# Will this change to a Trainium2 kernel pass its check?

The kernel runs 3 model parts in a row (llama1b, internvit, internlm) on the 8 cores of one Trainium2 chip. It is written with Tile and Bass and kept as a source tree under src/, which a build step joins into one file. The check builds it, runs it in the instruction-level simulator with the race detector on, and compares the outputs with a reference. The source before the change passes.

## The change

~~~diff
--- a/src/common/attention.py
+++ b/src/common/attention.py
@@ -27,7 +27,7 @@
         for a, _ in blocks(keys, P):
             flip(kit, ps[:, a : a + P], item["p"][:, a : a + P])
         item["pT"] = kit.arena.get(self.prefix + ".pT", [P, keys], BF16)
-        (kit.nc.scalar.copy if item["n"] % 5 == 4 else kit.nc.vector.tensor_copy)(item["pT"][:], ps[:])
+        (kit.nc.scalar.copy if item["n"] % 5 in (1, 4) else kit.nc.vector.tensor_copy)(item["pT"][:], ps[:])
     def product(self, item):
         h, n = item["h"], self.keys(item["i"]) // P
         for j in range(n):
@@ -39,7 +39,7 @@
         av = item["av"][:].rearrange("p (h e) -> p h e", h=n)
         kit.nc.vector.tensor_tensor(out=item["mix"][:], in0=av, in1=stat[:, 1, :n].unsqueeze(2).to_broadcast([P, n, 64]), op=ALU.mult)
     def finish(self, item):
-        ps = self.bank(item, 1, [P, self.heads // 2, P], BF16)
+        ps = self.bank(dict(i=item["i"], n=item["i"]), 2, [P, self.heads // 2, P], BF16)
         for a in range(self.heads // 2):
             flip(self.kit, ps[:, a, :], item["mix"][:, 2 * a : 2 * a + 2, :].rearrange("p h e -> p (h e)"))
         self.put(item["i"], ps)
--- a/src/llama1b/load.py
+++ b/src/llama1b/load.py
@@ -1,5 +1,4 @@
 from src.common import norms
-from src.common.arena import Banks
 from src.common.base import BF16, F32, P
 from src.common.flip import flip, put
 from src.llama1b.config import D, EPS, HALF, KD, TILES
@@ -16,19 +15,15 @@
         fetch_tile(k, s, t)
 def fetch_tile(k, s, t):
     k.stream.start(s.x[t], k.ins["llama1b_x"][t * P : (t + 1) * P, :])
-def run(k, s):
-    nc, arena = k.nc, k.arena
-    banks, s.r = Banks(arena, "flip", 0, 5), arena.get("l.r", [P, 2, 8], F32)
-    s.xT = [arena.get(f"l.xT{c}", [P, KD, HALF], BF16) for c in range(2)]
-    for c in range(2):
-        if c == 0:
-            factors(k, s, c)
-        for f in range(KD):
-            ps = banks.get([P, HALF], BF16)
-            for i in range(3):
-                flip(k, ps[:, i * P : (i + 1) * P], s.x[3 * c + i][:].rearrange("t (p k) -> t k p", k=KD)[:, f, :])
-            put(k, s.xT[c][:, f, :], ps[:], s.g_a[:, f : f + 1], engine="scalar" if f % 3 == 2 else "vector")
-            yield
+def start(k, s):
+    s.r, s.xT = k.arena.get("l.r", [P, 2, 8], F32), [k.arena.get(f"l.xT{c}", [P, KD, HALF], BF16) for c in range(2)]
+def run(k, s, c, banks):
+    for f in range(KD):
+        ps = banks.get([P, HALF], BF16)
+        for i in range(3):
+            flip(k, ps[:, i * P : (i + 1) * P], s.x[3 * c + i][:].rearrange("t (p k) -> t k p", k=KD)[:, f, :])
+        put(k, s.xT[c][:, f, :], ps[:], s.g_a[:, f : f + 1], engine="scalar" if f % 3 == 2 else "vector")
+        yield
 def factors(k, s, c):
     for t in range(3 * c, 3 * c + 3):
         norms.squares(k, s.r[:, 0, t : t + 1], s.x[t][:], k.arena.get("l.junk", [P, D], BF16)[:])
--- a/src/llama1b/plan.py
+++ b/src/llama1b/plan.py
@@ -4,9 +4,9 @@
     ("l.w_o", 2 * D * 2, 8, "load", "l.up0"), ("l.w_gate0", 8 * HID, 2, "l.attn0", "l.up1"), ("l.w_up0", 8 * HID, 2, "l.attn0", "l.up1"),
     ("l.w_gate1", 8 * HID, 2, "l.attn1", "l.up1b"), ("l.w_up1", 8 * HID, 2, "l.attn1", "l.up1b"),
     ("l.w_down", 2 * D * 2, 4, "l.down0", "l.down1"),
-    ("l.x", D * 2, 3, "load", "load"), ("l.x1h", D * 2, 3, "load", "l.qkv"), ("l.junk", D * 2, 1, "load", "l.attn0"), ("l.g_raw", 32, 1, "load", "load"), ("l.g_a", 64, 1, "load", "load"), ("l.r", 64, 1, "load", "l.attn0"),
-    ("l.xT0", KD * HALF * 2, 1, "load", "l.qkv"), ("l.xT1", KD * HALF * 2, 1, "load", "l.attn0"), ("l.diag", 512, 2, "load", "l.attn0"),
-    ("l.trig", TILES * 64, 2, "load", "l.qkv"), ("l.trig4", TILES * 256, 2, "load", "l.qkv"), ("l.trigT", T * 2, 2, "load", "l.attn0"), ("l.trigR", HALF * 4, 2, "load", "l.attn0"),
+    ("l.x", D * 2, 3, "load", "load"), ("l.x1h", D * 2, 3, "load", "l.qkv"), ("l.junk", D * 2, 1, "load", "l.attn0"), ("l.g_raw", 32, 1, "load", "load"), ("l.g_a", 64, 1, "load", "l.qkv"), ("l.r", 64, 1, "load", "l.attn0"),
+    ("l.xT0", KD * HALF * 2, 1, "load", "l.qkv"), ("l.xT1", KD * HALF * 2, 1, "load", "l.attn0"), ("l.diag", 512, 3, "load", "l.attn0"),
+    ("l.trig", TILES * 64, 2, "load", "l.qkv"), ("l.trig4", TILES * 256, 2, "load", "l.qkv"), ("l.trigT", T * 2, 2, "load", "l.attn0"), ("l.trigR", HALF * 4, 4, "load", "l.attn0"),
     ("l.qb", HALF * 2, 2, "l.qkv", "l.attn0"), ("l.rot", HALF * 4, 2, "l.qkv", "l.attn0"),
     ("l.q", 2 * HALF * 2, 2, "l.qkv", "l.attn1"), ("l.k", T * 4, 1, "l.qkv", "l.attn1"), ("l.v", TILES * 128, 1, "l.qkv", "l.attn1"),
     ("l.p", T * 2, 4, "l.attn0", "l.attn1"), ("l.pT", T * 2, 3, "l.attn0", "l.attn1"), ("l.stat", 32, 4, "l.attn0", "l.attn1"), ("l.mix", 512, 2, "l.attn0", "l.attn1"),
--- a/src/llama1b/qkv.py
+++ b/src/llama1b/qkv.py
@@ -16,17 +16,17 @@
     heads = [slice(0, 64), slice(64, P)]
     parts = [([(rows, s.k[rows, h, c * HALF : (c + 1) * HALF]) for h, rows in enumerate(heads)], lambda f: s.w_kk[:, f].rearrange("p a e -> p (a e)"), 1.0)]
     parts += [([(slice(0, P), s.q[c][:, a, :])], lambda f, a=a: s.w_q[:, f, a * P : (a + 1) * P], 0.125) for a in range(2)]
-    open_turn, tables = None, None
+    extra, open_turn = prepare(k, s, c), None
     for dst, w, scale in parts:
         ps = acc.get([P, HALF])
         for f in range(KD):
             nc.tensor.matmul(ps[:], lhsT=w(f), rhs=s.xT[c][:, f, :], start=f == 0, stop=f == KD - 1)
+            if f % 3 == 1:
+                next(extra, None)
             if f == 3 and open_turn:
                 open_turn()
-            if f == 8 and not tables:
-                tables = prepare(k, s, c)
             yield
-        open_turn = turn_later(k, s, tables, dst, ps, scale, swaps)
+        open_turn = turn_later(k, s, dst, ps, scale, swaps)
     for i in range(3):
         t, ps = 3 * c + i, acc.get([P, 64])
         for n, _ in enumerate(links(k, ps[:], ((s.xT[c][:, f, i * P : (i + 1) * P], s.w_v[:, f, :]) for f in range(KD)))):
@@ -36,14 +36,18 @@
         nc.scalar.activation(out=s.v[:, t, :], in_=ps[:], func=ACT.Copy, scale=s.r[:, 1, t : t + 1])
 def prepare(k, s, c):
     if c == 0:
-        rope.tables(k, s)
-    else:
-        load.factors(k, s, c)
-    load.roots(k, s, c)
-    return rope.scaled(k, s, c)
-def turn_later(k, s, tables, dst, ps, scale, swaps):
+        yield from rope.prepare(k, s)
+        load.roots(k, s, c)
+        yield
+    yield from rope.scaled(k, s, c)
+    if c == 0:
+        yield from [None] * 4
+        load.factors(k, s, 1)
+        yield
+        load.roots(k, s, 1)
+def turn_later(k, s, dst, ps, scale, swaps):
     def go():
         swapped = swaps.get([P, HALF])
-        rope.turn(k, tables, dst, rope.swap(k, s, ps[:], scale, swapped[:]), swapped[:])
+        rope.turn(k, s.tables, dst, rope.swap(k, s, ps[:], scale, swapped[:]), swapped[:])
     return go
 
--- a/src/llama1b/rope.py
+++ b/src/llama1b/rope.py
@@ -7,32 +7,36 @@
         raw = k.arena.get("l.trig", [P, TILES, 32], BF16)
         k.nc.scalar.dma_start(out=raw[:], in_=k.ins[name].rearrange("(p t) e -> p t e", t=TILES))
         s.trig_raw.append(raw)
-def tables(k, s):
-    nc, arena, s.trig = k.nc, k.arena, []
-    for n, raw in enumerate(s.trig_raw):
-        four = arena.get("l.trig4", [P, TILES, 4, 32], BF16)
-        nc.vector.tensor_copy(four[:], raw[:].unsqueeze(2).to_broadcast([P, TILES, 4, 32]))
-        ps, flat = arena.bank(5 + n, [P, T], BF16, "trig"), arena.get("l.trigT", [P, T], BF16)
-        for t in range(TILES):
-            flip(k, ps[:, t * P : (t + 1) * P], four[:, t].rearrange("p a e -> p (a e)"))
-        nc.vector.tensor_copy(flat[:].rearrange("p (c t) -> p c t", t=TILES), ps[:].rearrange("p (t c) -> p c t", t=TILES))
-        s.trig.append(flat)
+def prepare(k, s):
+    nc, arena, s.trig, fours = k.nc, k.arena, [], []
+    for raw in s.trig_raw:
+        fours.append(arena.get("l.trig4", [P, TILES, 4, 32], BF16))
+        nc.vector.tensor_copy(fours[-1][:], raw[:].unsqueeze(2).to_broadcast([P, TILES, 4, 32]))
     s.perm = arena.get("c.perm", [P, P], BF16)
     ident, view = (x[:].rearrange("p (h s e) -> p h s e", h=2, s=2) for x in (k.consts.ident, s.perm))
     nc.vector.tensor_scalar(out=view[:, :, 0, :], in0=ident[:, :, 1, :], scalar1=-1.0, scalar2=None, op0=ALU.mult)
     nc.vector.tensor_copy(view[:, :, 1, :], ident[:, :, 0, :])
+    yield
+    for n, four in enumerate(fours):
+        ps = arena.bank(5 + n, [P, T], BF16, "trig")
+        for t in range(TILES):
+            flip(k, ps[:, t * P : (t + 1) * P], four[:, t].rearrange("p a e -> p (a e)"))
+        s.trig.append(arena.get("l.trigT", [P, T], BF16))
+        nc.scalar.copy(s.trig[-1][:].rearrange("p (c t) -> p c t", t=TILES), ps[:].rearrange("p (t c) -> p c t", t=TILES))
+    yield
 def scaled(k, s, c):
-    nc, arena, ps = k.nc, k.arena, k.arena.bank(7, [P, HALF], name="spread")
+    nc, arena, ps, diags = k.nc, k.arena, k.arena.bank(7, [P, HALF], name="spread"), []
     for i in range(3):
-        diag = arena.get("l.diag", [P, P], F32)
-        nc.vector.tensor_scalar(out=diag[:], in0=k.consts.identf[:], scalar1=s.r[:, 1, 3 * c + i : 3 * c + i + 1], scalar2=None, op0=ALU.mult)
+        diags.append(arena.get("l.diag", [P, P], F32))
+        nc.vector.tensor_scalar(out=diags[i][:], in0=k.consts.identf[:], scalar1=s.r[:, 1, 3 * c + i : 3 * c + i + 1], scalar2=None, op0=ALU.mult)
+    yield
+    for i, diag in enumerate(diags):
         nc.tensor.matmul(ps[:, i * P : (i + 1) * P], lhsT=k.consts.onesf[:], rhs=diag[:], start=True, stop=True)
-    out = []
+    s.tables = []
     for flat in s.trig:
-        table = arena.get("l.trigR", [P, HALF], F32)
-        nc.vector.tensor_tensor(out=table[:], in0=flat[:, c * HALF : (c + 1) * HALF], in1=ps[:], op=ALU.mult)
-        out.append(table)
-    return out
+        s.tables.append(arena.get("l.trigR", [P, HALF], F32))
+        nc.vector.tensor_tensor(out=s.tables[-1][:], in0=flat[:, c * HALF : (c + 1) * HALF], in1=ps[:], op=ALU.mult)
+    yield
 def swap(k, s, src, scale, ps):
     flat = k.arena.get("l.qb", [P, HALF], BF16)
     k.nc.scalar.mul(flat[:], src, scale)
--- a/src/schedule.py
+++ b/src/schedule.py
@@ -38,10 +38,12 @@
     k.warm.run(7, 16)
     k.consts = consts.Consts(k)
     k.consts.fetch_vectors(k)
-    drain(load.run(k, s))
+    load.start(k, s)
+    load.factors(k, s, 0)
+    drain(load.run(k, s, 0, Banks(k.arena, "flip", 0, 5)))
     enter("l.qkv")
     qkv.start(k, s)
-    drain(qkv.run(k, s, 0, 0))
+    weave(qkv.run(k, s, 0, 0), load.run(k, s, 1, Banks(k.arena, "flip", 3, 2)), 0.25, 24)
     enter("l.attn0")
     weights.up(k, s, 0)
     oproj.residual(k, s)
~~~

## Review

The diff moves the second half of the flips from load into the weave with qkv, and changes banks, plan lifetimes and the attention bank. This read asks in what order src/schedule.py runs the phases around l.qkv and l.attn0.

~~~text
$ cat -n src/schedule.py | sed -n '1,80p'
1	from contextlib import ExitStack
2	from types import SimpleNamespace
3	from concourse import mybir
4	from src.common import collect, consts
5	from src.common.arena import Arena, Banks
6	from src.common.base import BF16, P
7	from src.common.exchange import opened
8	from src.common.stream import Stream
9	from src.common.warm import Warmer
10	from src.common.order import advance, drain, weave
11	from src.internlm import down as m_down
12	from src.internlm import norm as m_norm
13	from src.internlm import plan as m_plan
14	from src.internlm import up as m_up
15	from src.internlm import weights as m_weights
16	from src.internvit import attend as v_attend
17	from src.internvit import down as v_down
18	from src.internvit import norm as v_norm
19	from src.internvit import oproj as v_oproj
20	from src.internvit import plan as v_plan
21	from src.internvit import qkv as v_qkv
22	from src.internvit import up as v_up
23	from src.internvit import weights as v_weights
24	from src.internvit.config import KH, N
25	from src.llama1b import attend, down, load, oproj, plan, qkv, rope, up, weights
26	from src.llama1b.config import WIDE, place
27	ORDER = "load l.qkv l.attn0 l.attn1 l.up0 l.down0 l.up1 l.up1b l.down1 v.qkv v.attn v.oproj v.up v.down m.up m.down end".split()
28	IN_ORDER = {mybir.EngineType.PE, mybir.EngineType.Activation, mybir.EngineType.DVE, mybir.EngineType.Pool, mybir.EngineType.SP}
29	def llama_attention(k, s):
30	    enter, s.hA, s.hid, s.x1, s.recv, s.send = k.arena.enter, [], [], [], {}, {}
31	    load.fetch(k, s)
32	    weights.qkv(k, s)
33	    load.fetch_rest(k, s)
34	    s.w_gate, s.w_up = [], []
35	    weights.o(k, s)
36	    rope.fetch(k, s)
37	    k.warm = Warmer(k)
38	    k.warm.run(7, 16)
39	    k.consts = consts.Consts(k)
40	    k.consts.fetch_vectors(k)
41	    drain(load.run(k, s))
42	    enter("l.qkv")
43	    qkv.start(k, s)
44	    drain(qkv.run(k, s, 0, 0))
45	    enter("l.attn0")
46	    weights.up(k, s, 0)
47	    oproj.residual(k, s)
48	    k.consts.vectors(k, 3)
49	    attend.start(k, s)
50	    attention = attend.run(k, s)
51	    with opened(k, [attend.dst(s, 0)]) as x:
52	        weave(attention, qkv.run(k, s, 1, 5), 8, 0, 12)
53	        enter("l.attn1")
54	        weights.up(k, s, 1)
55	        advance(attention, 5)
56	        attend.send(x, s, 0)
57	    with opened(k, oproj.landing(k, s, 0), 4) as x:
58	        weave(attention, oproj.run(k, s, 0, x, 6), 6, 3, 11)
59	    with opened(k, [attend.dst(s, 1)]) as x:
60	        drain(attention)
61	        attend.send(x, s, 1)
62	def llama_mlp(k, s, v, m):
63	    enter = k.arena.enter
64	    enter("l.up0")
65	    ups = up.run(k, s, 0)
66	    with opened(k, oproj.landing(k, s, 1), 4) as x:
67	        advance(ups, 96)
68	        o = oproj.run(k, s, 1, x, 6)
69	        advance(o, 32)
70	        weave(ups, o, 0.1, 0, 60)
71	    enter("l.down0")
72	    weights.down(k, s)
73	    with opened(k, down.landing(k, s, 0, 0)) as x:
74	        drain(ups, down.share(k, s, 0, 0, Banks(k.arena, "y", 0, 4)))
75	        down.send(x, s, 0, 0)
76	    enter("l.up1")
77	    v_weights.attention(k, v)
78	    s.y = [k.arena.get("l.y0", [P, WIDE], BF16)]
79	    ups = up.run(k, s, 1)
80	    advance(ups, 80)
~~~

Lines 41 to 45 of src/schedule.py enter l.qkv after the load phase and l.attn0 after qkv.run; they left open how phases and tiles are placed. This read asks how src/common/arena.py gives offsets, slots, banks and the phase entry.

~~~text
$ cat -n src/common/arena.py | sed -n '1,80p'
1	from random import Random
2	from src.common.base import F32, size_of
3	LIMIT = 207 * 1024
4	ALIGN = 64
5	BANK = 2048
6	def up(n):
7	    return -(-n // ALIGN) * ALIGN
8	def fit(rows, at):
9	    placed, where, top = [], {}, 0
10	    for name, size, copies, first, last in rows:
11	        total, a, b = up(size) * copies, at[first], at[last]
12	        offset = 0
13	        for lo, hi in sorted((o, o + n) for o, n, c, d in placed if not (d < a or b < c)):
14	            if offset + total <= lo:
15	                break
16	            offset = max(offset, hi)
17	        placed.append((offset, total, a, b))
18	        where[name] = (offset, up(size), copies)
19	        top = max(top, offset + total)
20	    return where, top
21	def pack(rows, order):
22	    at = {stage: i for i, stage in enumerate(order)}
23	    dice = Random(1)
24	    for n in range(2000):
25	        key = lambda r: -up(r[1]) * r[2] * (1 if n == 0 else dice.uniform(0.4, 1) * (1 + n % 3 * (at[r[4]] - at[r[3]])))
26	        where, top = fit(sorted(rows, key=key), at)
27	        if top <= LIMIT:
28	            return where
29	    live = {s: sum(up(r[1]) * r[2] for r in rows if at[r[3]] <= at[s] <= at[r[4]]) for s in order}
30	    raise AssertionError(f"the buffers do not fit; bytes live in each stage: {live}")
31	class Arena:
32	    def __init__(self, tc, stack, rows, order):
33	        self.where, self.order, self.now = pack(rows, order), order, 0
34	        self.life = {name: (order.index(first), order.index(last)) for name, _, _, first, last in rows}
35	        self.sbuf = stack.enter_context(tc.sbuf_pool(name="arena", bufs=1))
36	        self.psum = stack.enter_context(tc.psum_pool(name="banks", bufs=1))
37	        self.turn = {}
38	    def enter(self, stage):
39	        self.now = self.order.index(stage)
40	    def get(self, name, shape, dtype):
41	        first, last = self.life[name]
42	        assert first <= self.now <= last, f"{name} in stage {self.order[self.now]}"
43	        offset, size, copies = self.where[name]
44	        n = self.turn[name] = self.turn.get(name, -1) + 1
45	        free = size_of(dtype)
46	        for d in shape[1:]:
47	            free *= d
48	        assert free <= size, f"{name}: {free} > {size} bytes"
49	        return self.sbuf.tile(list(shape), dtype, offset=offset + n % copies * size, name=name.replace(".", "_"))
50	    def bank(self, first, shape, dtype=F32, name="bank"):
51	        return self.psum.tile(list(shape), dtype, offset=first * BANK, name=name)
52	class Banks:
53	    def __init__(self, arena, name, first, count, width=1):
54	        self.arena, self.name, self.width = arena, name, width
55	        self.starts, self.n = list(range(first, first + count, width)), 0
56	    def get(self, shape, dtype=F32):
57	        start = self.starts[self.n % len(self.starts)]
58	        self.n += 1
59	        return self.arena.bank(start, shape, dtype, self.name)
~~~

src/common/arena.py line 49 places a tile by turn number and line 42 asserts only its phase. Open hazards: flip, acc, swaps, trig and spread banks; the attention bank; repacked SBUF offsets. This read asks which banks acc and swaps take in src/llama1b/qkv.py.

~~~text
$ cat -n src/llama1b/qkv.py | sed -n '1,60p'
1	from src.common.arena import Banks
2	from src.common.base import ACT, BF16, P
3	from src.common.matmul import links
4	from src.llama1b import load, rope
5	from src.llama1b.config import HALF, KD, T, TILES
6	def start(k, s):
7	    arena = k.arena
8	    s.q = [arena.get("l.q", [P, 2, HALF], BF16) for _ in range(2)]
9	    s.k, s.v = arena.get("l.k", [P, 2, T], BF16), arena.get("l.v", [P, TILES, 64], BF16)
10	    for h in range(2):
11	        k.nc.gpsimd.memset(s.k[64 - 64 * h : 128 - 64 * h, h, :], 0.0)
12	    s.w_kk = arena.get("l.w_kk", [P, KD, 2, 64], BF16)
13	    k.nc.vector.tensor_copy(s.w_kk[:], s.w_k[:].unsqueeze(2).to_broadcast([P, KD, 2, 64]))
14	def run(k, s, c, banks):
15	    nc, acc, swaps = k.nc, Banks(k.arena, "qkv", banks, 2), Banks(k.arena, "swap", banks + 2, 1)
16	    heads = [slice(0, 64), slice(64, P)]
17	    parts = [([(rows, s.k[rows, h, c * HALF : (c + 1) * HALF]) for h, rows in enumerate(heads)], lambda f: s.w_kk[:, f].rearrange("p a e -> p (a e)"), 1.0)]
18	    parts += [([(slice(0, P), s.q[c][:, a, :])], lambda f, a=a: s.w_q[:, f, a * P : (a + 1) * P], 0.125) for a in range(2)]
19	    open_turn, tables = None, None
20	    for dst, w, scale in parts:
21	        ps = acc.get([P, HALF])
22	        for f in range(KD):
23	            nc.tensor.matmul(ps[:], lhsT=w(f), rhs=s.xT[c][:, f, :], start=f == 0, stop=f == KD - 1)
24	            if f == 3 and open_turn:
25	                open_turn()
26	            if f == 8 and not tables:
27	                tables = prepare(k, s, c)
28	            yield
29	        open_turn = turn_later(k, s, tables, dst, ps, scale, swaps)
30	    for i in range(3):
31	        t, ps = 3 * c + i, acc.get([P, 64])
32	        for n, _ in enumerate(links(k, ps[:], ((s.xT[c][:, f, i * P : (i + 1) * P], s.w_v[:, f, :]) for f in range(KD)))):
33	            if i == 0 and n == 7:
34	                open_turn()
35	            yield
36	        nc.scalar.activation(out=s.v[:, t, :], in_=ps[:], func=ACT.Copy, scale=s.r[:, 1, t : t + 1])
37	def prepare(k, s, c):
38	    if c == 0:
39	        rope.tables(k, s)
40	    else:
41	        load.factors(k, s, c)
42	    load.roots(k, s, c)
43	    return rope.scaled(k, s, c)
44	def turn_later(k, s, tables, dst, ps, scale, swaps):
45	    def go():
46	        swapped = swaps.get([P, HALF])
47	        rope.turn(k, tables, dst, rope.swap(k, s, ps[:], scale, swapped[:]), swapped[:])
48	    return go
~~~

Line 52 of src/schedule.py weaves attention with qkv.run for the second half. This read asks which bank numbers src/common/attention.py takes for scores, flips, the product and finish, and in which order they run.

~~~text
$ cat -n src/common/attention.py | sed -n '1,75p'
1	from src.common.base import ACT, ALU, BF16, F32, P, X, blocks
2	from src.common.flip import flip
3	class Attention:
4	    def __init__(self, k, prefix, heads, tiles, q, key, v, put, causal, banks):
5	        self.kit, self.prefix, self.heads, self.tiles, self.q, self.k, self.v, self.put, self.causal, self.banks = k, prefix, heads, tiles, q, key, v, put, causal, banks
6	    def bank(self, item, which, shape, dtype=F32):
7	        of = self.banks(item["i"])[which]
8	        return self.kit.arena.bank(of[item["n"] % len(of)], shape, dtype, ("s", "pT", "av")[which])
9	    def keys(self, i):
10	        return (i + 1) * P if self.causal else self.tiles * P
11	    def score(self, item):
12	        kit, i, h = self.kit, item["i"], item["h"]
13	        nc, mm, c, q, keys = kit.nc, kit.nc.tensor.matmul, kit.consts, self.q(h, i), self.keys(i)
14	        s, full = self.bank(item, 0, [P, -(-keys // 512) * 512]), keys - P if self.causal else keys
15	        for a, n in blocks(full, 512):
16	            mm(s[:, a : a + n], lhsT=q, rhs=self.k(h, a, a + n), start=True, stop=True)
17	        if self.causal:
18	            mm(s[:, full:keys], lhsT=q, rhs=self.k(h, full, keys), start=True, stop=False)
19	            mm(s[:, full:keys], lhsT=c.ident[:], rhs=c.mask[:], start=False, stop=True)
20	        top, total = item["stat"][:, 0, h : h + 1], item["stat"][:, 1, h : h + 1]
21	        nc.vector.tensor_reduce(out=top, in_=s[:, :keys], op=ALU.max, axis=X, negate=True)
22	        item["p"] = kit.arena.get(self.prefix + ".p", [P, keys], BF16)
23	        nc.scalar.activation(out=item["p"][:], in_=s[:, :keys], func=ACT.Exp, bias=top, accum_out=total)
24	    def turn(self, item):
25	        kit, keys = self.kit, self.keys(item["i"])
26	        ps = self.bank(item, 1, [P, keys], BF16)
27	        for a, _ in blocks(keys, P):
28	            flip(kit, ps[:, a : a + P], item["p"][:, a : a + P])
29	        item["pT"] = kit.arena.get(self.prefix + ".pT", [P, keys], BF16)
30	        (kit.nc.scalar.copy if item["n"] % 5 == 4 else kit.nc.vector.tensor_copy)(item["pT"][:], ps[:])
31	    def product(self, item):
32	        h, n = item["h"], self.keys(item["i"]) // P
33	        for j in range(n):
34	            self.kit.nc.tensor.matmul(item["av"][:, h * 64 : h * 64 + 64], lhsT=item["pT"][:, j * P : (j + 1) * P], rhs=self.v(h, j), start=j == 0, stop=j == n - 1)
35	    def divide(self, item):
36	        kit, n, stat = self.kit, self.heads, item["stat"]
37	        kit.nc.vector.reciprocal(stat[:, 1, :n], stat[:, 1, :n])
38	        item["mix"] = kit.arena.get(self.prefix + ".mix", [P, n, 64], BF16)
39	        av = item["av"][:].rearrange("p (h e) -> p h e", h=n)
40	        kit.nc.vector.tensor_tensor(out=item["mix"][:], in0=av, in1=stat[:, 1, :n].unsqueeze(2).to_broadcast([P, n, 64]), op=ALU.mult)
41	    def finish(self, item):
42	        ps = self.bank(item, 1, [P, self.heads // 2, P], BF16)
43	        for a in range(self.heads // 2):
44	            flip(self.kit, ps[:, a, :], item["mix"][:, 2 * a : 2 * a + 2, :].rearrange("p h e -> p (h e)"))
45	        self.put(item["i"], ps)
46	    def run(self, tiles):
47	        todo, items = [(i, h) for i in tiles for h in range(self.heads)], []
48	        last = lambda n: 0 <= n < len(todo) and todo[n][1] == self.heads - 1
49	        for n in range(len(todo) + 5):
50	            if n < len(todo):
51	                i, h = todo[n]
52	                if h == 0:
53	                    shared = dict(stat=self.kit.arena.get(self.prefix + ".stat", [P, 2, 4], F32), av=self.bank(dict(i=i, n=i), 2, [P, self.heads * 64]))
54	                items.append(dict(i=i, h=h, n=n, **shared))
55	                self.score(items[n])
56	            yield
57	            if 2 <= n < len(todo) + 2:
58	                self.turn(items[n - 2])
59	            if 3 <= n < len(todo) + 3:
60	                self.product(items[n - 3])
61	            if last(n - 3):
62	                self.divide(items[n - 3])
63	            if last(n - 4):
64	                self.finish(items[n - 4])
~~~

Finish now takes the av bank of tile i. This read asks which av, s and pT banks src/llama1b/attend.py gives.

~~~text
$ cat -n src/llama1b/attend.py | sed -n '1,50p'
1	from src.common import owners
2	from src.common.attention import Attention
3	from src.common.base import BF16, CORES, P
4	from src.llama1b.config import HALF, HEADS, TILES
5	def start(k, s):
6	    nc, arena = k.nc, k.arena
7	    s.mixT = [arena.get("l.mixT", [P, CORES, 2, owners.OWN], BF16) for _ in range(2)]
8	    s.mixO = [arena.get("l.mixO", [P, 2 * HALF + owners.RUN], BF16) for _ in range(2)]
9	    for mix in s.mixO:
10	        nc.gpsimd.memset(mix[:, 2 * HALF :], 0.0)
11	def run(k, s):
12	    nc = k.nc
13	    def put(i, ps):
14	        j = i % 3 * owners.RUN
15	        for a in range(2):
16	            nc.scalar.copy(s.mixT[i // 3][:, :, a, j : j + owners.RUN], ps[:, a, :].rearrange("p (r i) -> p r i", i=owners.RUN))
17	    banks = lambda i: ((0, 2), (1, 3) if i < 4 else (4,), (4,) if i < 3 else (5,))
18	    q = lambda h, i: s.q[i // 3][:, h // 2, i % 3 * P : (i % 3 + 1) * P]
19	    return Attention(k, "l", HEADS, TILES, q, lambda h, a, b: s.k[:, h % 2, a:b], lambda h, j: s.v[:, j, :], put, True, banks).run(range(TILES))
20	def dst(s, half):
21	    return s.mixO[half][:, : 2 * HALF].rearrange("p (r m) -> p r m", r=CORES)
22	def send(x, s, half):
23	    x.scatter((dst(s, half), s.mixT[half][:].rearrange("p s a m -> p s (a m)"), "R p S m -> S p R m"))
~~~

src/llama1b/attend.py line 17 gives bank 4 or 5 as the av bank. Hazard: in one step product of tile 1 head 0 writes av before finish of tile 0 takes the same bank. This search asks where the documents handle tiles with an explicit offset.

~~~text
$ grep -rnE 'offset.*(overlap|tile)|overlap|release|deadlock' docs
(library or docs, not printed)
~~~

The search of docs pointed to docs/trainium-docs/programming-models/02-tile.md, lines 29 to 50, on tiles placed by hand. This read asks which waits tiles with offsets get when they share bytes and are both live.

~~~text
$ cat -n docs/trainium-docs/programming-models/02-tile.md | sed -n '26,80p'
(library or docs, not printed)
~~~

The same file is likely to say what Tile refuses. This search asks where the documents speak of a tile that is still used after a tile above it was written, of slot waits, and of a cycle.

~~~text
$ grep -rnE 'slot wait|wait.*cycle|still (in use|live)|later use|last use|Deadlock detected|same bytes|by hand' docs/trainium-docs/programming-models
(library or docs, not printed)
~~~

02-tile.md line 48 showed that the first write of a tile placed with an offset waits for the last use of the tiles that were written before it on the same bytes. This read asks what a fixed order does when a slot is freed later on the same engine.

~~~text
$ cat -n docs/trainium-docs/programming-models/02-tile.md | sed -n '186,216p'
(library or docs, not printed)
~~~

The documents' passage on a fixed order counts only if the kernel asks for one. This search asks where src/ uses IN_ORDER, manual_schedule or a priority.

~~~text
$ grep -rnE 'IN_ORDER|manual_schedule|priority|Arena\(|PLAN' src
src/internvit/plan.py:2:PLAN = [
src/schedule.py:28:IN_ORDER = {mybir.EngineType.PE, mybir.EngineType.Activation, mybir.EngineType.DVE, mybir.EngineType.Pool, mybir.EngineType.SP}
src/schedule.py:166:        k.arena = Arena(tc, stack, consts.PLAN + plan.PLAN + v_plan.PLAN + m_plan.PLAN, ORDER)
src/schedule.py:167:        stack.enter_context(tc.manual_schedule(engines=IN_ORDER))
src/internlm/plan.py:2:PLAN = [
src/common/consts.py:10:PLAN = [
src/llama1b/plan.py:2:PLAN = [
~~~

02-tile.md line 206 says that the build stops if an instruction in the fixed order needs a pool slot which nothing but a later instruction of the same engine frees; src/schedule.py line 167 asks for the written order on the engines of line 28. This read asks the Llama configuration for HEADS and TILES, needed for the step of each product and finish.

~~~text
$ cat -n src/llama1b/config.py | sed -n '1,40p'
1	from src.common.base import EIGHT
2	NAME = "llama1b"
3	T, D = 768, 2048
4	TILES = T // 128
5	KD = D // 128
6	HEADS = 4
7	COLS = 256
8	HID = 1024
9	KH = HID // 128
10	HALF = 384
11	WIDE = 1024
12	PARTS = [slice(f, f + 4) for f in range(0, KD, 4)]
13	EPS = 1e-6
14	SHARDS = {
15	    "llama1b_w_q": (None, EIGHT), "llama1b_w_k": (None, EIGHT), "llama1b_w_v": (None, EIGHT),
16	    "llama1b_w_gate": (None, EIGHT), "llama1b_w_up": (None, EIGHT), "llama1b_w_down": (EIGHT, None),
17	}
18	def place(half, block):
19	    return half if block == 0 else 1 - half
~~~

The finish tile is written by flip and read by put. This read asks which engine flip in src/common/flip.py writes on.

~~~text
$ cat -n src/common/flip.py | sed -n '1,30p'
1	from src.common.base import ACT, ALU, P
2	def flip(k, out_psum, src, row=0):
3	    block = slice(row, row + src.shape[0])
4	    k.nc.tensor.transpose(out_psum, src, k.consts.ident[block, block])
5	def flip_row(k, ps, src, row=0):
6	    for f in range(src.shape[1] // P):
7	        flip(k, ps[:, f, : src.shape[0]], src[:, f * P : (f + 1) * P], row)
8	def put(k, dst, src, gain=None, bias=None, engine="vector"):
9	    nc = k.nc
10	    if engine == "scalar":
11	        nc.scalar.activation(out=dst, in_=src, func=ACT.Identity, scale=1.0 if gain is None else gain, bias=0.0 if bias is None else bias)
12	    elif gain is None:
13	        nc.vector.tensor_copy(dst, src)
14	    elif bias is None:
15	        nc.vector.tensor_scalar(out=dst, in0=src, scalar1=gain, scalar2=None, op0=ALU.mult)
16	    else:
17	        nc.vector.tensor_scalar(out=dst, in0=src, scalar1=gain, scalar2=bias, op0=ALU.mult, op1=ALU.add)
~~~

src/common/flip.py line 4 puts flips on the tensor engine. The cycle of finish in bank 4 rests on lines that were read; the SBUF packing stays open because the packer's placement was not computed.

## Verdict

1. The change moves second-half flips into qkv, splits the rope tables into steps, enlarges plan rows, and moves finish from the pT banks to the av bank.
2. Before, finish in llama1b took bank 3 for tiles 0 to 3 and bank 4 for tiles 4 and 5 (src/llama1b/attend.py line 17; its item has the odd n = 4i+3), away from av in bank 4 for tiles 0 to 2 and bank 5 from tile 3.
3. Now, for tiles 0 to 2, av and finish both take bank 4. With four heads, the last item of tile 0 is n=3; finish(0) comes at step 3+4=7. Product of tile 1 head 0 (n=4) comes at step 4+3=7, earlier in the step (attention.py lines 59 to 64). So av of tile 1 is already written when the flips of finish(0) come.
4. 02-tile.md line 48: those flips wait for the last use of av of tile 1, which is divide(1). Divide reads the products of heads 1 to 3, which stand behind the flips on the tensor engine. src/schedule.py lines 28 and 167 fix that order. Divide itself is on the vector engine, so the cycle runs through it: the flips wait for divide, and divide waits for products behind the flips. The build likely stops.
5. Closed: first-half banks are acc 0 and 1, swap 2, flip 3 and 4, trig 5 and 6, spread 7. Tables are ready at f=13 of part one, before the turn at f=3 of part two; three diag and four trigR copies cover their uses.
6. Open: SBUF packing was not computed. The cycle weighs most.

Forecast: deadlock.

## The check

~~~text
tile_stack_llama1b_internvit_internlm.py: 40 modules, 1161 lines
E   concourse.bass_interp.DeadlockException: Deadlock detected!
E   Tile l_w_up1_970 (needed by I-4377, InstRemoteWaitInc from src/common/stream.py:9) is waiting for a slot of tag 'offset=65536 bytes=8192 bufs=1 align_bytes=32' of pool 'arena' (bufs=1); live tiles on the bytes of that tag's free slots: l_xT1_248.
E   Tile av_863 (needed by I-864, InstMatmult from src/common/flip.py:4) is waiting for a slot of tag 'offset=8192 bytes=2048 bufs=1 align_bytes=32' of pool 'banks' (bufs=1); all of that tag's slots are held by av_756.
E   If the tiles on a line above must be live at the same time, raise bufs= for their tag or give some of them another tag.
E   If tiles on the same bytes must be live at the same time, give one of them other bytes, for example with offset= or a larger ring window.
Core 0 deadlocked waiting for tile slot l_w_up1_970 (space=SB, bytes=1048576, tag=Some("offset=65536 bytes=8192 bufs=1 align_bytes=32_arena_95")) in I-4377
Core 0 deadlocked waiting for tile slot av_863 (space=PSUM, bytes=262144, tag=Some("offset=8192 bytes=2048 bufs=1 align_bytes=32_banks_98")) in I-864
(cores stuck: [0]; every core's waits and its program are in check.log)
1 failed
~~~

## Finding the cause

The output names a tile av at offset 8192 of pool banks, which is 4 times 2048, so bank 4, needed by a flip and held by another av. This search asks whether the library claims a slot at the first write or in the order of the tile calls, which decides whether moving finish ahead of product suffices.

~~~text
$ grep -rnE 'first (write|use|writ)|allocation order|order of (allocation|the tile)|claim(s|ed)? (a|its|the) slot|lazily' lib/concourse/tile.py
(library or docs, not printed)
~~~

Do the documents say when a tile of a pool takes its slot, at the tile call or at the first write?

~~~text
$ grep -rnE 'first write|takes? (a|its) slot|allocat.*(order|lazy|lazi)' docs/trainium-docs/programming-models/02-tile.md
(library or docs, not printed)
~~~

The patch touches the step order in src/common/attention.py. This read asks whether the lines of run stand as before in the changed source.

~~~text
$ cat -n src/common/attention.py | sed -n '38,66p'
38	        item["mix"] = kit.arena.get(self.prefix + ".mix", [P, n, 64], BF16)
39	        av = item["av"][:].rearrange("p (h e) -> p h e", h=n)
40	        kit.nc.vector.tensor_tensor(out=item["mix"][:], in0=av, in1=stat[:, 1, :n].unsqueeze(2).to_broadcast([P, n, 64]), op=ALU.mult)
41	    def finish(self, item):
42	        ps = self.bank(dict(i=item["i"], n=item["i"]), 2, [P, self.heads // 2, P], BF16)
43	        for a in range(self.heads // 2):
44	            flip(self.kit, ps[:, a, :], item["mix"][:, 2 * a : 2 * a + 2, :].rearrange("p h e -> p (h e)"))
45	        self.put(item["i"], ps)
46	    def run(self, tiles):
47	        todo, items = [(i, h) for i in tiles for h in range(self.heads)], []
48	        last = lambda n: 0 <= n < len(todo) and todo[n][1] == self.heads - 1
49	        for n in range(len(todo) + 5):
50	            if n < len(todo):
51	                i, h = todo[n]
52	                if h == 0:
53	                    shared = dict(stat=self.kit.arena.get(self.prefix + ".stat", [P, 2, 4], F32), av=self.bank(dict(i=i, n=i), 2, [P, self.heads * 64]))
54	                items.append(dict(i=i, h=h, n=n, **shared))
55	                self.score(items[n])
56	            yield
57	            if 2 <= n < len(todo) + 2:
58	                self.turn(items[n - 2])
59	            if 3 <= n < len(todo) + 3:
60	                self.product(items[n - 3])
61	            if last(n - 3):
62	                self.divide(items[n - 3])
63	            if last(n - 4):
64	                self.finish(items[n - 4])
~~~

This search asks which further waits check.log lists around av_863 and av_756.

~~~text
$ grep -rnE 'av_863|av_756|I-864|mix_|xT1_248' check.log
3:Core 0, ins I-865, InstMatmult from src/common/flip.py:4 deadlocked waiting for instruction I-864, InstMatmult from src/common/flip.py:4 to start in instruction I-865
4:Core 0, ins I-866, InstTensorCopy from src/llama1b/attend.py:16 deadlocked waiting for instruction I-864, InstMatmult from src/common/flip.py:4 to complete in instruction I-866
6:Core 0, ins I-867, InstTensorCopy from src/llama1b/attend.py:16 deadlocked waiting for instruction I-864, InstMatmult from src/common/flip.py:4 to complete in instruction I-867
184:Core 0, ins I-986, InstMatmult from src/common/attention.py:34 deadlocked waiting for instruction I-864, InstMatmult from src/common/flip.py:4 to start in instruction I-986
187:Core 0, ins I-987, InstMatmult from src/common/attention.py:34 deadlocked waiting for instruction I-864, InstMatmult from src/common/flip.py:4 to start in instruction I-987
190:Core 0, ins I-988, InstMatmult from src/common/attention.py:34 deadlocked waiting for instruction I-864, InstMatmult from src/common/flip.py:4 to start in instruction I-988
241:Core 0, ins I-1009, InstMatmult from src/common/attention.py:34 deadlocked waiting for instruction I-864, InstMatmult from src/common/flip.py:4 to start in instruction I-1009
245:Core 0, ins I-1010, InstMatmult from src/common/attention.py:34 deadlocked waiting for instruction I-864, InstMatmult from src/common/flip.py:4 to start in instruction I-1010
249:Core 0, ins I-1011, InstMatmult from src/common/attention.py:34 deadlocked waiting for instruction I-864, InstMatmult from src/common/flip.py:4 to start in instruction I-1011
286:Core 0, ins I-1025, InstMatmult from src/common/attention.py:34 deadlocked waiting for instruction I-864, InstMatmult from src/common/flip.py:4 to start in instruction I-1025
291:Core 0, ins I-1026, InstMatmult from src/common/attention.py:34 deadlocked waiting for instruction I-864, InstMatmult from src/common/flip.py:4 to start in instruction I-1026
297:Core 0, ins I-1027, InstMatmult from src/common/attention.py:34 deadlocked waiting for instruction I-864, InstMatmult from src/common/flip.py:4 to start in instruction I-1027
341:Core 0, ins I-1042, InstMatmult from src/common/attention.py:34 deadlocked waiting for instruction I-864, InstMatmult from src/common/flip.py:4 to start in instruction I-1042
346:Core 0, ins I-1043, InstMatmult from src/common/attention.py:34 deadlocked waiting for instruction I-864, InstMatmult from src/common/flip.py:4 to start in instruction I-1043
352:Core 0, ins I-1044, InstMatmult from src/common/attention.py:34 deadlocked waiting for instruction I-864, InstMatmult from src/common/flip.py:4 to start in instruction I-1044
370:Core 0, ins I-1047, InstTensorTensor from src/common/attention.py:40 deadlocked waiting for instruction I-864, InstMatmult from src/common/flip.py:4 to start in instruction I-1047
[cut]
~~~

02-tile.md line 48 puts the wait of a tile placed with an offset at its first write; whether slots are claimed in call order stays open. Lines 59 to 64 are unchanged. The question for the run is whether finish before product removes the cycle.

The message names av_863, needed by flip I-864, and av_756, which holds bank 4 (8192 = 4 times 2048). The changed finish (src/common/attention.py line 42) takes the av bank of tile i, and by src/llama1b/attend.py line 17 bank 4 serves both tile 0 and tile 1. At n=7, product of item 4 (tile 1, head 0) writes av of tile 1 first, at line 60; finish of tile 0 follows at line 64 and needs the same bank. That bank is freed by divide of tile 1, which needs products of heads 1 to 3; they stand behind I-864 on the tensor engine in the written order. The l_w_up1 wait on l_xT1 is likely a consequence, since readers of xT1 wait behind I-864.

~~~diff
--- a/src/common/attention.py
+++ b/src/common/attention.py
@@ -56,10 +56,10 @@
             yield
             if 2 <= n < len(todo) + 2:
                 self.turn(items[n - 2])
+            if last(n - 4):
+                self.finish(items[n - 4])
             if 3 <= n < len(todo) + 3:
                 self.product(items[n - 3])
             if last(n - 3):
                 self.divide(items[n - 3])
-            if last(n - 4):
-                self.finish(items[n - 4])
 
~~~

The check likely passes. At n=7 the flips of finish for tile 0 come after divide at n=6 and before the first product of tile 1, so bank 4 is free at that time. The w_up1 wait likely goes with it. The remaining risk is that Tile claims slots in the order of the tile calls.

~~~text
tile_stack_llama1b_internvit_internlm.py: 40 modules, 1161 lines
Relative error of output 0 in the simulator: 4.107e-03
Relative error of output 1 in the simulator: 5.169e-03
Relative error of output 2 in the simulator: 6.528e-03
1 passed
~~~

The fix was run again with one part left out at a time (lines of the changed kernel):
- src/common/attention.py:59: needed; without it: E   AssertionError: Releasing unallocated Tile BassTileRelease(name='I-4573', opcode='TileRelease', engine=EngineType.SP, debug=OpDebugInfo(op_name=None, tensorizer_id=None, filename='
- src/common/attention.py:63: needed; without it: E   concourse.bass_interp.DeadlockException: Deadlock detected!

## Why

The change put finish's tile into the av bank of its own tile i, which is bank 4 for llama1b's tiles 0 to 2 (src/llama1b/attend.py line 17). At n=7, product of tile 1, head 0, came first and wrote av_756; flip I-864 of finish(0) then needed the same bank for av_863. Divide of tile 1, the last use of av_756, needed the products of heads 1 to 3, which stood behind I-864 on the tensor engine. The build deadlocked, naming both tiles. With only finish moved ahead of product, the check passed. The other wait, l_w_up1_970, went with the same patch, so the runs do not isolate its cause.

Finish in the next tile's av bank failed after that tile's first product; it held in a separate bank, and in the av bank ahead of that product.

Read before the verdict: src/schedule.py:1-80, src/common/arena.py:1-80, src/llama1b/qkv.py:1-60, src/common/attention.py:1-75, src/llama1b/attend.py:1-50, docs/trainium-docs/programming-models/02-tile.md:26-80, docs/trainium-docs/programming-models/02-tile.md:186-216, src/llama1b/config.py:1-40, src/common/flip.py:1-30.
